# Will this change to a Trainium2 kernel pass its check?

The kernel runs 3 model parts in a row (fnetl, yuan, dsdec) on the 8 cores of one Trainium2 chip. It is written with Tile and Bass and kept as a source tree under src/, which a build step joins into one file. The check builds it, runs it in the instruction-level simulator with the race detector on, and compares the outputs with a reference. The source before the change passes.

## The change

~~~diff
--- a/src/common/exchange.py
+++ b/src/common/exchange.py
@@ -12,6 +12,8 @@
     return Part(src, dst, dict(repeat="R p f -> S p R f"))
 def scatter(src, dst):
     return Part(src, dst, dict(rearrange="R p S f -> S p R f"))
+def scatter_tokens(src, dst):
+    return Part(src, dst, dict(rearrange="R (S b) c -> S (b R) c"))
 def scatter_rows(src, dst):
     return Part(src, dst, dict(rearrange="R (S h) c -> S R h c"))
 def to_root(src, dst, slot):
--- a/src/common/plan.py
+++ b/src/common/plan.py
@@ -31,7 +31,6 @@
     "COS2": ("K", 2400, (128, 320), bf),
     "SIN2": ("K", 3040, (128, 320), bf),
     "M3": ("K", 3680, (128, 128), bf),
-    "M3S": ("K", 3936, (128, 64), bf),
     "STAT": ("K", 4064, (128, 64), f32),
     "LNR": ("K", 4320, (128, 160), f32),
     "GCR": ("K", 4960, (3, 512), bf),
@@ -125,8 +124,9 @@
     "HID3": ("W9", 1344, (128, 6, 24), bf),
     "Y2R0": ("W11", 0, (128, 1024), bf),
     "Y2R1": ("W11", 2048, (128, 1024), bf),
-    "QS": ("W13", 0, (128, 8, 36), bf),
-    "GQ": ("W13", 576, (128, 8, 36), bf),
+    "QS": ("OUT", 0, (24, 1224), bf),
+    "GQ": ("OUT", 2464, (24, 1224), bf),
+    "KT": ("W13", 0, (128, 3), bf),
     "GC": ("OUT", 6144, (24, 2, 512), bf),
     "GCT": ("W13", 1152, (128, 2, 4, 24), bf),
     "QB": ("W13", 1920, (128, 4, 24), bf),
--- a/src/dsdec/config.py
+++ b/src/dsdec/config.py
@@ -7,7 +7,8 @@
 HID = 5472 // 8
 FT = [(128 * m, min(128, HID - 128 * m)) for m in range(6)]
 SCALE = 0.072168784
-ROW = 36
+HEAD_ROW = LATENT + TURNED
+ROW = 2 * HEAD_ROW + DOWN
 ALL = ("core_a", "core_b", "hbm")
 SPEC = {
     "dsdec_w_q": (None, ALL),
--- a/src/dsdec/new_token.py
+++ b/src/dsdec/new_token.py
@@ -1,21 +1,34 @@
 from concourse import mybir
 from src.common.layout import cols
-from src.dsdec.config import DOWN, KC, LATENT, MINE
+from src.dsdec.config import B, DOWN, HEAD_ROW, KC, LATENT, MINE
 ACTF, ALU, BF = mybir.ActivationFunctionType, mybir.AluOpType, mybir.dt.bfloat16
-def latent_row(kit, rows_bank):
+FIRST = 7 * DOWN
+def latent_row(kit, first_bank, rest_bank):
     nc, a, pe, act, dve = kit.nc, kit.arena, kit.pe, kit.act, kit.dve
-    rows = a.bank(rows_bank, 576, rows=MINE, dtype=BF)
+    down = a["GQ"][:, 2 * HEAD_ROW :]
+    first, rest = a.bank(first_bank, FIRST, rows=MINE), a.bank(rest_bank, DOWN, rows=MINE)
     for r in range(8):
-        ins = nc.tensor.transpose(rows[:, DOWN * r : DOWN * r + DOWN], a["GQ"][:DOWN, r, 30:33], a["CB"][:DOWN, :DOWN])
+        out = first[:, DOWN * r : DOWN * r + DOWN] if r < 7 else rest
+        ins = nc.tensor.matmul(out, a["CB"][:B, r:B:8], down, start=True, stop=True)
     pe.hold(nc.scalar, pe.tick(ins))
-    total, log, rate = (a["STAT"][:MINE, 48 + j : 49 + j] for j in range(3))
-    act.tick(nc.scalar.activation(a["DR"][:MINE, :LATENT], rows[:, :LATENT], ACTF.Square, accum_out=total))
-    act.chain()
-    act.tick(nc.scalar.activation(log, total, ACTF.Ln, bias=a["EPS"][:MINE], scale=1.0 / LATENT))
+    total, log, rate = a["STAT"][:MINE, 48:50], a["STAT"][:MINE, 50:51], a["STAT"][:MINE, 51:52]
+    pieces = ((slice(0, FIRST), first), (slice(FIRST, LATENT), rest[:, : LATENT - FIRST]))
+    for j, (at, piece) in enumerate(pieces):
+        act.tick(nc.scalar.activation(a["DR"][:MINE, at], piece, ACTF.Square, accum_out=total[:, j : j + 1]))
+    act.hold(nc.vector)
+    dve.hold(nc.scalar, dve.tick(nc.vector.tensor_reduce(rate, total, mybir.AxisListType.X, ALU.add)))
+    act.tick(nc.scalar.activation(log, rate, ACTF.Ln, bias=a["EPS"][:MINE], scale=1.0 / LATENT))
     act.chain()
     act.hold(nc.vector, act.tick(nc.scalar.activation(rate, log, ACTF.Exp, scale=-0.5)))
-    lat = a["LNB"][:MINE, :]
-    return dve.tick(nc.vector.scalar_tensor_tensor(lat, rows[:, :LATENT], rate, a["GCR"][:, :], ALU.mult, ALU.mult))
+    for at, piece in pieces:
+        ins = nc.vector.scalar_tensor_tensor(a["LNB"][:MINE, at], piece, rate, a["GCR"][:, at], ALU.mult, ALU.mult)
+    return dve.tick(ins)
+def key_column(kit, bank):
+    nc, a, pe, dve = kit.nc, kit.arena, kit.pe, kit.dve
+    out = a.bank(bank, B, rows=64, dtype=BF)
+    key = a["GQ"][:, 2 * HEAD_ROW + DOWN - 64 :]
+    pe.hold(nc.vector, pe.tick(nc.tensor.transpose(out, key, a["CB"][:B, :B])))
+    return dve.tick(nc.vector.tensor_copy(a["KT"][:64, :], out[:, 7:B:8]))
 def turned(kit, made, turned_bank, key_bank):
     nc, a, pe, dve = kit.nc, kit.arena, kit.pe, kit.dve
     dve.hold(nc.tensor, made)
@@ -23,7 +36,7 @@
     for k in range(KC):
         nc.tensor.transpose(out[:, 4 * k : 4 * k + 3], a["LNB"][:MINE, cols(k)], a["CB"][:MINE, :MINE])
     key = a.bank(key_bank, MINE, rows=64)
-    ins = nc.tensor.matmul(key, a["M3S"][:DOWN, :], a["GQ"][:DOWN, 7, 30:33], start=True, stop=True)
+    ins = nc.tensor.matmul(key, a["M3"][:64, 0:64], a["KT"][:64, :], start=True, stop=True)
     pe.hold(nc.vector, pe.tick(ins))
     nc.vector.tensor_copy(a["LNT"][:, 0:KC, :], out.rearrange("p (k b) -> p k b", b=4)[:, :, 0:3])
     return dve.tick(nc.vector.tensor_copy(a["LNT"][:64, KC, :], key))
--- a/src/dsdec/stage_attend.py
+++ b/src/dsdec/stage_attend.py
@@ -1,9 +1,26 @@
 from concourse import mybir
 from src.common.constants import BLOCKS
 from src.dsdec import new_token
-from src.dsdec.config import KC, MINE, TILES
+from src.dsdec.config import B, HEAD_ROW, KC, MINE, TILES
 ACTF, ALU, AX, BF = mybir.ActivationFunctionType, mybir.AluOpType, mybir.AxisListType, mybir.dt.bfloat16
 ROWS = 96
+def place_queries(kit, banks):
+    nc, a, pe, act, dve = kit.nc, kit.arena, kit.pe, kit.act, kit.dve
+    out = []
+    for head in range(2):
+        turned = a.bank(banks[head], (KC + 1) * B, dtype=BF).rearrange("p (k t) -> p k t", t=B)
+        for k in range(KC + 1):
+            rows = 128 if k < KC else 64
+            first = HEAD_ROW * head + 128 * k
+            ins = nc.tensor.transpose(turned[:rows, k, :], a["GQ"][:, first : first + rows], a["CB"][:B, :B])
+        line, engine = (act, nc.scalar) if head else (dve, nc.vector)
+        copy = nc.scalar.copy if head else nc.vector.tensor_copy
+        pe.hold(engine, pe.tick(ins))
+        place = a["QP"][:, :, :, 0:16].rearrange("p k b (r h) -> p k b r h", h=2)[:, :, :, :, head]
+        copy(place[:, 0:KC], turned[:, 0:KC, :].rearrange("p k (b r) -> p k b r", b=MINE))
+        last = copy(place[:64, KC], turned[:64, KC, :].rearrange("p (b r) -> p b r", b=MINE))
+        out.append((line, line.tick(last)))
+    return out
 def scores(kit, half):
     nc, a = kit.nc, kit.arena
     cols = slice(512 * half, 512 * half + 512)
@@ -77,12 +94,12 @@
     nc, a, pe, act, dve = kit.nc, kit.arena, kit.pe, kit.act, kit.dve
     with kit.section("dsdec_attend") as s:
         kit.warm(s, 4, 1)
-        got = a["GQ"][:, :, 0:30].rearrange("p r (k h) -> p k r h", h=2)
-        queries = a["QP"][:, :, :, 0:16].rearrange("p k b (r h) -> p (k b) r h", h=2)
-        placed = dve.tick(nc.vector.tensor_copy(queries, got))
-        row = new_token.latent_row(kit, 5)
-        kit.stream.feed(until="WU3", after=(pe, pe.n))
-        dve.hold(nc.tensor, placed)
+        placed = place_queries(kit, (0, 1))
+        row = new_token.latent_row(kit, 5, 6)
+        new_token.key_column(kit, 7)
+        kit.stream.feed(until="WD3", after=(pe, pe.n))
+        for line, count in placed:
+            line.hold(nc.tensor, count)
         counts = [scores(kit, 0)]
         turned = new_token.turned(kit, row, 7, 3)
         counts.append(scores(kit, 1))
@@ -94,8 +111,8 @@
         act.tick(nc.scalar.mul(a["CTX"][:ROWS, :], a.bank(6, 512, rows=ROWS), rate))
         s.ends(act, a["CTX"])
         s.last()
-        s.ends(pe, *a.get("QP", "LATT", "ROTT", "GQ", "CB", "LNB", "M3S", "LNT", "PR", "PD", "PRT", "LAT"))
-        s.ends(act, *a.get("DR", "STAT", "EPS", "PR", "PRT"))
-        s.ends(dve, *a.get("GQ", "QP", "LNB", "GCR", "LNT", "STAT", "PR", "PD", "PRT", "CB"))
+        s.ends(pe, *a.get("QP", "LATT", "ROTT", "GQ", "CB", "LNB", "M3", "KT", "LNT", "PR", "PD", "PRT", "LAT"))
+        s.ends(act, *a.get("QP", "DR", "STAT", "EPS", "PR", "PRT"))
+        s.ends(dve, *a.get("QP", "KT", "LNB", "GCR", "LNT", "STAT", "PR", "PD", "PRT", "CB"))
         s.ends_all(pe, act, dve)
 
--- a/src/dsdec/stage_cache.py
+++ b/src/dsdec/stage_cache.py
@@ -1,7 +1,6 @@
 from concourse import mybir
 from src.common.constants import IDENT, TURN_D
 from src.common.layout import cols
-from src.common.stream import Load
 from src.dsdec.config import KC, TILES
 ALU, BF = mybir.AluOpType, mybir.dt.bfloat16
 def turn_tiles(kit, banks, jobs):
@@ -22,24 +21,18 @@
 def prepare_weights(kit):
     nc, a, pe, act, dve = kit.nc, kit.arena, kit.pe, kit.act, kit.dve
     with kit.section("dsdec_prepare") as s:
-        nc.vector.memset(a["M3S"][:], 0.0)
         nc.vector.memset(a["QP"][:], 0.0)
-        dve.tick(nc.vector.memset(a["QS"][:], 0.0))
-        s.ends(dve, a["QS"])
         turn = nc.vector.tensor_scalar_mul(a["M3"][:64, 64:128], a["CB"][:64, TURN_D : TURN_D + 64], a["TURN3"][:64, 1:2])
         dve.tick(turn)
         dve.chain()
         m3, cos = a["M3"][:64, 0:64], a["TURN3"][:64, 0:1]
-        rotation = nc.vector.scalar_tensor_tensor(m3, a["CB"][:64, IDENT : IDENT + 64], cos, a["M3"][:64, 64:128], ALU.mult, ALU.add)
-        dve.hold(nc.scalar, dve.tick(rotation))
-        kit.stream.aside(nc.scalar, [Load("M3S", a["M3S"], a["M3S"][8:72, :], m3)])
-        s.at(kit.stream.side, kit.stream.side_count, (a["M3"],))
+        dve.tick(nc.vector.scalar_tensor_tensor(m3, a["CB"][:64, IDENT : IDENT + 64], cos, a["M3"][:64, 64:128], ALU.mult, ALU.add))
         jobs = [(a["WUKT"][:, h, :], [a["WUK"][:, k, 128 * h : 128 * h + 128] for k in range(KC)], 128) for h in range(2)]
         turn_tiles(kit, (0, 1, 2, 3), jobs + sequence_jobs(kit, 0))
         s.last()
         s.ends(pe, *a.get("WUK", "LAT", "ROT", "CB"))
         s.ends(act, *a.get("WUKT", "LATT", "ROTT"))
-        s.ends(dve, *a.get("WUKT", "LATT", "ROTT", "QP", "M3", "M3S", "TURN3"))
+        s.ends(dve, *a.get("WUKT", "LATT", "ROTT", "QP", "M3", "TURN3"))
         s.ends_all(pe, act, dve)
 def sequence_jobs(kit, b):
     a, jobs = kit.arena, []
--- a/src/dsdec/stage_enter.py
+++ b/src/dsdec/stage_enter.py
@@ -14,7 +14,7 @@
             x = a["X3T"][:, half * part : half * part + half, :]
             line.tick(copy(x, total.rearrange("p (m t) -> p m t", m=half)))
             s.ends(line, a["X3T"])
-        kit.stream.feed(16.5, after=(pe, pe.n))
+        kit.stream.feed(32.5, after=(pe, pe.n))
         s.last()
         s.ends(pe, a["CB"])
         s.ends_all(pe, act, dve)
--- a/src/dsdec/stage_ffn.py
+++ b/src/dsdec/stage_ffn.py
@@ -9,7 +9,6 @@
         ident, total = a["CB"][:, :128], a.bank(0, KD * B)
         nc.tensor.matmul(total, ident, a["X3T"][:], start=True, stop=False)
         kit.warm(s, 5, 4)
-        kit.stream.feed(until="WD3", after=(pe, pe.n))
         dve.tick(zero_tail(nc.vector, a["HID3"]))
         for r in range(8):
             ins = nc.tensor.matmul(total, ident, a["GO"][:, r, :], start=False, stop=r == 7)
@@ -42,7 +41,6 @@
             made = dve.tick(nc.vector.tensor_tensor(a["HID3"][:rows, m, :], a["SG3"][:rows, m, :], factor, MULT))
         s.ends(pe, a["H3T"])
         dve.hold(nc.tensor, made)
-        kit.stream.hold(nc.tensor, "WD3")
         for part in range(2):
             out = a.bank(3 + part, KD // 2 * B).rearrange("p (m t) -> p m t", m=KD // 2)
             for m in range(KD // 2):
--- a/src/dsdec/stage_queries.py
+++ b/src/dsdec/stage_queries.py
@@ -1,13 +1,7 @@
 from concourse import mybir
 from src.dsdec import small_norm
-from src.dsdec.config import B, DOWN, KC, KD, SCALE
+from src.dsdec.config import B, DOWN, HEAD_ROW, KD, LATENT, SCALE
 ACTF = mybir.ActivationFunctionType
-def contract(kit, out, weights, first, count, moving):
-    for k in range(KD):
-        ins = kit.nc.tensor.matmul(out, weights[:, k, first : first + count], moving[:, k, :], start=k == 0, stop=k == KD - 1)
-    return ins
-def by_owner(block, b=3):
-    return block.rearrange("p k (s b) -> p k s b", b=b)
 def run(kit):
     nc, a, pe, act, dve = kit.nc, kit.arena, kit.pe, kit.act, kit.dve
     with kit.section("dsdec_queries") as s:
@@ -16,31 +10,33 @@
         dve.hold(nc.tensor, small_norm.run(kit, x3, "dsdec_g_a", a.bank(7, B), squared=squared))
         heads = a.bank(0, 4 * B).rearrange("p (j t) -> p j t", j=4)
         for j, (first, count) in enumerate(((0, 128), (192, 128), (128, 64), (320, 64))):
-            ins = contract(kit, heads[:count, j, :], a["WQ3"], first, count, h)
+            for k in range(KD):
+                w = a["WQ3"][:, k, first : first + count]
+                ins = nc.tensor.matmul(heads[:count, j, :], w, h[:, k, :], start=k == 0, stop=k == KD - 1)
         pe.hold(nc.scalar, pe.tick(ins))
         nc.scalar.copy(a["QB"][:, 0:2, :], heads[:, 0:2, :])
         raw = act.tick(nc.scalar.copy(a["QB"][:64, 2:4, :], heads[:64, 2:4, :]))
-        down = a.bank(1, B, rows=DOWN)
-        pe.hold(nc.vector, pe.tick(contract(kit, down, a["WKV"], 0, DOWN, h)))
-        dve.tick(nc.vector.tensor_copy(a["QS"][:DOWN, :, 30:33], down.rearrange("p (s b) -> p s b", b=3)))
+        down = a.bank(1, DOWN, rows=B)
+        for k in range(KD):
+            ins = nc.tensor.matmul(down, h[:, k, :], a["WKV"][:, k, :], start=k == 0, stop=k == KD - 1)
+        pe.hold(nc.vector, pe.tick(ins))
+        row = a["QS"]
+        dve.tick(nc.vector.tensor_copy(row[:, 2 * HEAD_ROW :], down))
         act.hold(nc.tensor, raw)
         for head in range(2):
-            latent = a.bank(2 + head, KC * B).rearrange("p (k t) -> p k t", k=KC)
-            for k in range(KC):
-                ins = nc.tensor.matmul(latent[:, k, :], a["WUKT"][:, head, 128 * k : 128 * k + 128], a["QB"][:, head, :], start=True, stop=True)
+            latent = a.bank(2 + head, LATENT, rows=B)
+            ins = nc.tensor.matmul(latent, a["QB"][:, head, :], a["WUKT"][:, head, :], start=True, stop=True)
             line, engine = (dve, nc.vector) if head else (act, nc.scalar)
             scaled = nc.vector.tensor_scalar_mul if head else nc.scalar.mul
             pe.hold(engine, pe.tick(ins))
-            out = a["QS"][:, :, 0:24].rearrange("p s (k b h) -> p k s b h", k=KC, h=2)[:, :, :, :, head]
-            line.tick(scaled(out, by_owner(latent), SCALE))
-        turned = a.bank(4, 2 * B, rows=64).rearrange("p (h t) -> p h t", h=2)
+            line.tick(scaled(row[:, HEAD_ROW * head : HEAD_ROW * head + LATENT], latent, SCALE))
+        turned = a.bank(4, 128, rows=B).rearrange("p (h e) -> p h e", h=2)
         for head in range(2):
-            ins = nc.tensor.matmul(turned[:, head, :], a["M3"][:64, 0:64], a["QB"][:64, 2 + head, :], start=True, stop=True)
+            ins = nc.tensor.matmul(turned[:, head, :], a["QB"][:64, 2 + head, :], a["M3"][:64, 0:64], start=True, stop=True)
         pe.hold(nc.scalar, pe.tick(ins))
-        out = a["QS"][:64, :, 24:30].rearrange("p s (b h) -> p h s b", h=2)
-        act.tick(nc.scalar.mul(out, by_owner(turned), SCALE))
-        s.ends(act, a["QS"])
-        s.ends(dve, a["QS"])
+        act.tick(nc.scalar.mul(row[:, : 2 * HEAD_ROW].rearrange("p (h c) -> p h c", h=2)[:, :, LATENT:], turned, SCALE))
+        s.ends(act, row)
+        s.ends(dve, row)
         s.last()
         s.ends(pe, *a.get("SQ3", "ONES_B", "H3T", "WQ3", "WKV", "WUKT", "QB", "M3"))
         s.ends(act, *a.get("X3T", "SQ3", "LNR", "EPS", "QB"))
--- a/src/schedule.py
+++ b/src/schedule.py
@@ -1,5 +1,5 @@
 from concourse import mybir
-from src.common.exchange import gather, scatter, scatter_rows, to_root
+from src.common.exchange import gather, scatter, scatter_rows, scatter_tokens, to_root
 from src.common.kit import Kit
 from src.dsdec import config as dsdec_config
 from src.dsdec import loads as dsdec_loads
@@ -59,7 +59,7 @@
     stage_cache.turn_sequence(kit, 2)
     stage_enter.run(kit)
     stage_queries.run(kit)
-    send(scatter(a["QS"][:], a["GQ"][:]))
+    send(scatter_tokens(a["QS"][:], a["GQ"][:]))
     stage_finish.run(kit)
     stage_attend.run(kit)
     send(*(scatter_rows(a["CTX"][32 * b : 32 * b + 16, :], a["GC"][8 * b : 8 * b + 8]) for b in range(3)))
~~~

## Review

The diff moves QS and GQ into the region OUT, adds KT in W13 and drops M3S from K. Starting from the plan.py hunk: how large are the regions OUT and W13, and which other tiles in the first 80 lines share them with QS, GQ and KT?

~~~text
$ cat -n src/common/plan.py | sed -n '1,80p'
1	from concourse import mybir
2	bf, f32 = mybir.dt.bfloat16, mybir.dt.float32
3	REGIONS = {
4	    "K": 7552,
5	    "A": 44032,
6	    "B": 32768,
7	    "C": 24576,
8	    "D": 16384,
9	    "F": 27648,
10	    "H": 12288,
11	    "OUT": 10240,
12	    "IN": 10240,
13	    "W1": 2560,
14	    "W2": 6144,
15	    "W6": 4864,
16	    "W7": 1280,
17	    "W8": 1280,
18	    "W9": 1664,
19	    "W11": 4096,
20	    "W12": 768,
21	    "W13": 2304,
22	}
23	PLACES = {
24	    "CB": ("K", 0, (128, 640), bf),
25	    "ONES_B": ("K", 1280, (128, 128), bf),
26	    "IDF": ("K", 1536, (128, 128), f32),
27	    "VECB": ("K", 2048, (128, 108), bf),
28	    "YGA": ("K", 2272, (128, 16), f32),
29	    "EPS": ("K", 2336, (128, 1), f32),
30	    "TURN3": ("K", 2368, (128, 2), bf),
31	    "COS2": ("K", 2400, (128, 320), bf),
32	    "SIN2": ("K", 3040, (128, 320), bf),
33	    "M3": ("K", 3680, (128, 128), bf),
34	    "M3S": ("K", 3936, (128, 64), bf),
35	    "STAT": ("K", 4064, (128, 64), f32),
36	    "LNR": ("K", 4320, (128, 160), f32),
37	    "GCR": ("K", 4960, (3, 512), bf),
38	    "QP": ("K", 5984, (128, 5, 3, 32), bf),
39	    "MASK": ("K", 7488, (128, 1), f32),
40	    "ZERO": ("K", 6976, (128, 256), bf),
41	    "X": ("A", 0, (128, 5, 1024), bf),
42	    "CD": ("A", 10240, (128, 8, 1024), bf),
43	    "SD": ("A", 26624, (128, 8, 1024), bf),
44	    "CT": ("C", 0, (128, 2, 640), bf),
45	    "X1R": ("C", 0, (128, 8, 80), f32),
46	    "CTT": ("C", 2560, (128, 5, 160), bf),
47	    "PT": ("C", 4160, (128, 8, 2, 80), bf),
48	    "XO": ("C", 6720, (128, 1024), bf),
49	    "TABF": ("C", 8768, (128, 512), f32),
50	    "VECR": ("C", 10816, (128, 128), bf),
51	    "CSN": ("C", 11584, (128, 2, 3, 128), bf),
52	    "Y0R": ("C", 13120, (128, 1024), bf),
53	    "H1": ("C", 15360, (128, 4, 640), bf),
54	    "WU1": ("D", 0, (128, 8, 512), bf),
55	    "WD1": ("D", 8192, (128, 4, 1024), bf),
56	    "FOLD": ("H", 0, (128, 4, 256), bf),
57	    "VS": ("W1", 0, (128, 8, 80), f32),
58	    "CV": ("W2", 0, (128, 8, 80), f32),
59	    "SQ": ("W2", 2560, (128, 8, 80), bf),
60	    "X1B0": ("W2", 3840, (128, 4, 80), bf),
61	    "X1B1": ("W2", 4480, (128, 4, 80), bf),
62	    "VB": ("W7", 0, (128, 8, 80), bf),
63	    "Y0T": ("W8", 0, (128, 8, 80), bf),
64	    "Y0G": ("F", 0, (80, 8, 1024), bf),
65	    "OUT0": ("OUT", 0, (128, 8, 320), bf),
66	    "OUT1": ("OUT", 5120, (128, 8, 320), bf),
67	    "IN0": ("IN", 0, (128, 8, 320), bf),
68	    "IN1": ("IN", 5120, (128, 8, 320), bf),
69	    "WG": ("A", 0, (128, 16, 688), bf),
70	    "WU": ("A", 22016, (128, 16, 688), bf),
71	    "WQ": ("B", 0, (128, 16, 256), bf),
72	    "WK": ("B", 8192, (128, 16, 256), bf),
73	    "WV": ("B", 16384, (128, 16, 256), bf),
74	    "WO": ("B", 24576, (128, 2, 2048), bf),
75	    "WDN": ("C", 0, (128, 6, 2048), bf),
76	    "ZN": ("W12", 0, (128, 8, 40), bf),
77	    "GZ": ("IN", 0, (128, 8, 320), bf),
78	    "GZC": ("IN", 5120, (128, 8, 320), bf),
79	    "PTT": ("D", 0, (128, 2, 3, 320), bf),
80	    "V": ("D", 3840, (128, 3, 256), bf),
~~~

Lines 4-21 give OUT 10240 bytes and W13 2304, and lines 65-66 put OUT0 and OUT1 in OUT; later tiles were not shown. From the same diff hunk: which remaining tiles lie in OUT and W13 beside QS, GQ and KT?

~~~text
$ cat -n src/common/plan.py | sed -n '81,158p'
81	    "P": ("D", 5376, (128, 2, 3, 320), bf),
82	    "QK": ("D", 9216, (128, 4, 320), bf),
83	    "AB": ("D", 11776, (128, 2, 2, 320), bf),
84	    "MIX": ("D", 14336, (128, 2, 320), bf),
85	    "X2": ("W1", 0, (128, 16, 40), f32),
86	    "HT": ("W2", 0, (128, 16, 40), f32),
87	    "SQ2": ("W2", 2560, (128, 16, 40), bf),
88	    "H2T0": ("W2", 3840, (128, 8, 40), bf),
89	    "H2T1": ("W2", 4480, (128, 8, 40), bf),
90	    "HID": ("W6", 0, (128, 6, 320), bf),
91	    "SG": ("W9", 0, (128, 2, 320), bf),
92	    "Y1T": ("W8", 0, (128, 16, 40), bf),
93	    "Y1R": ("W11", 0, (128, 2048), bf),
94	    "XM": ("W11", 0, (128, 16, 24), bf),
95	    "P24": ("W7", 0, (128, 2, 8, 24), bf),
96	    "WG3": ("A", 0, (128, 16, 684), bf),
97	    "WU3": ("A", 21888, (128, 16, 684), bf),
98	    "LATT": ("B", 0, (128, 4, 3, 1024), bf),
99	    "ROTT": ("B", 24576, (128, 3, 1024), bf),
100	    "WQ3": ("D", 0, (128, 16, 384), bf),
101	    "WKV": ("D", 12288, (128, 16, 72), bf),
102	    "LAT": ("F", 0, (128, 3, 8, 512), bf),
103	    "ROT": ("F", 24576, (128, 3, 8, 64), bf),
104	    "WUK": ("H", 0, (128, 4, 256), bf),
105	    "WUV": ("H", 2048, (128, 4, 256), bf),
106	    "WUKT": ("B", 30720, (128, 2, 512), bf),
107	    "WO3": ("H", 4096, (128, 2, 2048), bf),
108	    "GX0": ("W2", 0, (128, 8, 192), bf),
109	    "GX1": ("W2", 3072, (128, 8, 192), bf),
110	    "X3T": ("W12", 0, (128, 16, 24), bf),
111	    "GO": ("OUT", 0, (128, 8, 384), bf),
112	    "X4": ("W1", 0, (128, 16, 24), f32),
113	    "HT3": ("W2", 0, (128, 16, 24), f32),
114	    "DR": ("W2", 0, (128, 576), f32),
115	    "SQ3": ("W2", 2560, (128, 16, 24), bf),
116	    "H3T": ("W2", 3840, (128, 16, 24), bf),
117	    "PR": ("W6", 0, (128, 1040), bf),
118	    "PRT": ("W6", 2080, (128, 9, 96), bf),
119	    "CTX": ("W6", 3808, (128, 512), bf),
120	    "OS": ("W7", 0, (128, 16, 24), bf),
121	    "Y2T": ("W8", 0, (128, 16, 24), bf),
122	    "SG3": ("W9", 0, (128, 6, 24), f32),
123	    "FS0": ("W9", 576, (128, 8, 24), bf),
124	    "FS1": ("W9", 960, (128, 8, 24), bf),
125	    "HID3": ("W9", 1344, (128, 6, 24), bf),
126	    "Y2R0": ("W11", 0, (128, 1024), bf),
127	    "Y2R1": ("W11", 2048, (128, 1024), bf),
128	    "QS": ("W13", 0, (128, 8, 36), bf),
129	    "GQ": ("W13", 576, (128, 8, 36), bf),
130	    "GC": ("OUT", 6144, (24, 2, 512), bf),
131	    "GCT": ("W13", 1152, (128, 2, 4, 24), bf),
132	    "QB": ("W13", 1920, (128, 4, 24), bf),
133	    "MX3": ("W13", 2112, (128, 2, 24), bf),
134	    "LNT": ("W13", 2208, (128, 5, 3), bf),
135	    "PD": ("W13", 2240, (128, 3), bf),
136	    "LNB": ("D", 14592, (128, 512), bf),
137	}
~~~

Lines 4-21 of plan.py give the sizes of OUT and W13, not who is live when. The diff changes the QS send in src/schedule.py to scatter_tokens and moves stream feeds in the stages of src/dsdec: in what order do the stages and sends run around stage_queries, and what uses OUT tiles before them?

~~~text
$ cat -n src/schedule.py | sed -n '1,80p'
1	from concourse import mybir
2	from src.common.exchange import gather, scatter, scatter_rows, to_root
3	from src.common.kit import Kit
4	from src.dsdec import config as dsdec_config
5	from src.dsdec import loads as dsdec_loads
6	from src.dsdec import stage_attend, stage_cache, stage_enter, stage_out, stage_queries
7	from src.dsdec import stage_ffn as dsdec_ffn
8	from src.dsdec import stage_finish as dsdec_finish
9	from src.fnetl import config as fnetl_config
10	from src.fnetl import loads as fnetl_loads
11	from src.fnetl import stage_ffn, stage_norm, stage_rows
12	from src.yuan import config as yuan_config
13	from src.yuan import loads as yuan_loads
14	from src.yuan import prepare, stage_attention, stage_finish
15	from src.yuan import stage_ffn as yuan_ffn
16	from src.yuan import stage_norm as yuan_norm
17	def spec():
18	    return {**fnetl_config.SPEC, **yuan_config.SPEC, **dsdec_config.SPEC}
19	def flat(t):
20	    return t[:].rearrange("p m t -> p (m t)")
21	def run(tc, ins, outs):
22	    kit = Kit(tc, ins, outs)
23	    kit.stream.plan(fnetl_loads.plan(kit), yuan_loads.plan(kit), dsdec_loads.plan(kit))
24	    fnetl(kit)
25	    yuan(kit)
26	    dsdec(kit)
27	    assert not kit.stream.pending, kit.stream.pending[0].key
28	def gather_halves(kit, name):
29	    kit.exchange.send(*(gather(flat(kit.arena[f"{name}{part}"]), kit.arena[f"IN{part}"][:]) for part in range(2)))
30	def scatter_parts(kit):
31	    kit.exchange.send(*(scatter(kit.arena[f"OUT{part}"][:], kit.arena[f"IN{part}"][:]) for part in range(2)))
32	def store(kit, out, rows):
33	    for _ in kit.exchange.on_root([mybir.EngineType.SP]):
34	        kit.nc.sync.dma_start(out, rows, max_dma_last_dim=2048)
35	def fnetl(kit):
36	    stage_rows.run(kit, kit.nc.scalar.partition_id())
37	    gather_halves(kit, "X1B")
38	    stage_ffn.run(kit)
39	    scatter_parts(kit)
40	    stage_norm.run(kit)
41	def yuan(kit):
42	    a, send = kit.arena, kit.exchange.send
43	    send(gather(flat(a["ZN"]), a["GZ"][:]), to_root(a["Y0R"][:80, :], a["Y0G"][:], lambda r: a["Y0G"][:, r, :]))
44	    prepare.turn_angles(kit, 0)
45	    prepare.zero_short_block(kit)
46	    stage_attention.run(kit)
47	    store(kit, kit.outs[0][:, :].rearrange("(r p) f -> p r f", r=8), a["Y0G"][:])
48	    scatter_parts(kit)
49	    yuan_norm.run(kit)
50	    gather_halves(kit, "H2T")
51	    yuan_ffn.run(kit)
52	    last_rows = [gather(a["P24"][:, part].rearrange("p m t -> p (m t)"), a[f"GX{part}"][:]) for part in range(2)]
53	    rows = [scatter(a[f"OUT{part}"][:], a[f"IN{part}"][:]) for part in range(2)]
54	    send(*last_rows, *rows)
55	def dsdec(kit):
56	    nc, a, send = kit.nc, kit.arena, kit.exchange.send
57	    stage_cache.prepare_weights(kit)
58	    stage_cache.turn_sequence(kit, 1)
59	    stage_cache.turn_sequence(kit, 2)
60	    stage_enter.run(kit)
61	    stage_queries.run(kit)
62	    send(scatter(a["QS"][:], a["GQ"][:]))
63	    stage_finish.run(kit)
64	    stage_attend.run(kit)
65	    send(*(scatter_rows(a["CTX"][32 * b : 32 * b + 16, :], a["GC"][8 * b : 8 * b + 8]) for b in range(3)))
66	    stage_out.run(kit)
67	    y1 = nc.dram_tensor("y1_rows", [320, 2048], mybir.dt.bfloat16)
68	    send(gather(flat(a["OS"]), a["GO"][:]), to_root(a["Y1R"][:40, :], y1[:, :], lambda r: y1[40 * r : 40 * r + 40, :]))
69	    dsdec_ffn.run(kit)
70	    send(*(to_root(flat(a[f"FS{part}"]), a[f"IN{part}"][:], lambda r, part=part: a[f"IN{part}"][:, r, 0:192]) for part in range(2)))
71	    store(kit, kit.outs[1][:, :], y1[:, :])
72	    dsdec_finish.run(kit)
73	    for part in range(2):
74	        cols = slice(1024 * part, 1024 * part + 1024)
75	        nc.sync.dma_start(kit.outs[2][:, cols], a[f"Y2R{part}"][:24, :])
~~~

Schedule lines 53-68 put the OUT0 and OUT1 scatter before stage_queries and GC, GO after; plan.py 111, 130 place GO and GC in OUT, and 131, 134, 135 place GCT, LNT, PD in W13. The diff uses act.hold(nc.vector) without a count: how do tick, hold and chain count and wait?

~~~text
$ cat -n src/common/lines.py | sed -n '1,60p'
1	class Line:
2	    def __init__(self, tc, engine, name):
3	        self.engine = engine
4	        self.sem = tc.alloc_semaphore(f"line_{name}")
5	        self.n = 0
6	    def tick(self, instruction):
7	        instruction.then_inc(self.sem, 1)
8	        self.n += 1
9	        return self.n
10	    def hold(self, engine, count=None):
11	        engine.wait_ge(self.sem, self.n if count is None else count)
12	    def chain(self):
13	        self.engine.wait_ge(self.sem, self.n)
~~~

Lines 6-12 show hold waits for the current count or a given earlier count. In the diff turned holds the count row, made before the KT copy of key_column. From the hunk of stage_attend.py: does scores, between key_column and turned, add a wait, and which banks are in use?

~~~text
$ cat -n src/dsdec/stage_attend.py | sed -n '1,80p'
1	from concourse import mybir
2	from src.common.constants import BLOCKS
3	from src.dsdec import new_token
4	from src.dsdec.config import KC, MINE, TILES
5	ACTF, ALU, AX, BF = mybir.ActivationFunctionType, mybir.AluOpType, mybir.AxisListType, mybir.dt.bfloat16
6	ROWS = 96
7	def scores(kit, half):
8	    nc, a = kit.nc, kit.arena
9	    cols = slice(512 * half, 512 * half + 512)
10	    for k in range(KC + 1):
11	        for b in range(MINE):
12	            q, keys = (a["QP"][:, k, b, :], a["LATT"][:, k, b, cols]) if k < KC else (a["QP"][:64, k, b, :], a["ROTT"][:64, b, cols])
13	            out = a.bank(half, 512)[32 * b : 32 * b + 32, :]
14	            ins = nc.tensor.matmul(out, q, keys, start=k == 0, stop=k == KC)
15	    return kit.pe.tick(ins)
16	def new_score(kit):
17	    nc, a, pe = kit.nc, kit.arena, kit.pe
18	    for b in range(MINE):
19	        for k in range(KC + 1):
20	            rows = 128 if k < KC else 64
21	            out = a.bank(2, 1)[32 * b : 32 * b + 32, :]
22	            ins = nc.tensor.matmul(out, a["QP"][:rows, k, b, :], a["LNT"][:rows, k, b : b + 1], start=k == 0, stop=k == KC)
23	    return pe.tick(ins)
24	def softmax(kit, counts):
25	    nc, a, pe, act, dve = kit.nc, kit.arena, kit.pe, kit.act, kit.dve
26	    stat = a["STAT"]
27	    top, total = stat[:ROWS, 16:19], stat[:ROWS, 24:27]
28	    low, whole, rate = (stat[:ROWS, 32 + j : 33 + j] for j in range(3))
29	    banks = [a.bank(0, 512, rows=ROWS), a.bank(1, 512, rows=ROWS), a.bank(2, 1, rows=ROWS)]
30	    for i, bank in enumerate(banks):
31	        pe.hold(nc.vector, counts[i])
32	        dve.tick(nc.vector.tensor_reduce(top[:, i : i + 1], bank, AX.X, ALU.max))
33	    dve.chain()
34	    dve.hold(nc.scalar, dve.tick(nc.vector.tensor_reduce(low, top, AX.X, ALU.max, negate=True)))
35	    done = []
36	    for i, bank in enumerate(banks):
37	        cols = slice(512 * i, 512 * i + 512) if i < 2 else slice(1024, 1025)
38	        ins = nc.scalar.activation(a["PR"][:ROWS, cols], bank, ACTF.Exp, bias=low, accum_out=total[:, i : i + 1])
39	        done.append(act.tick(ins))
40	    act.hold(nc.vector, done[2])
41	    dve.tick(nc.vector.tensor_reduce(whole, total, AX.X, ALU.add))
42	    dve.chain()
43	    dve.tick(nc.vector.reciprocal(rate, whole))
44	    fresh = dve.tick(nc.vector.tensor_scalar_mul(a["PD"][:ROWS, :], a["CB"][:ROWS, BLOCKS : BLOCKS + 3], a["PR"][:ROWS, 1024:1025]))
45	    return done, fresh, rate
46	def context(kit, done, fresh):
47	    nc, a, pe, act, dve = kit.nc, kit.arena, kit.pe, kit.act, kit.dve
48	    ident, prt = a["CB"], a["PRT"]
49	    moved = []
50	    for half in range(2):
51	        act.hold(nc.tensor, done[half])
52	        turned = a.bank(3 + half, 4 * ROWS, dtype=BF)
53	        for t in range(4):
54	            at = 128 * (4 * half + t)
55	            ins = nc.tensor.transpose(turned[:, ROWS * t : ROWS * t + ROWS], a["PR"][:ROWS, at : at + 128], ident[:ROWS, :ROWS])
56	        line, engine = (act, nc.scalar) if half else (dve, nc.vector)
57	        copy = nc.scalar.copy if half else nc.vector.tensor_copy
58	        pe.hold(engine, pe.tick(ins))
59	        moved.append((line, line.tick(copy(prt[:, 4 * half : 4 * half + 4, :].rearrange("p t r -> p (t r)"), turned))))
60	    dve.hold(nc.tensor, fresh)
61	    last = a.bank(5, ROWS, rows=MINE, dtype=BF)
62	    pe.hold(nc.vector, pe.tick(nc.tensor.transpose(last, a["PD"][:ROWS, :], ident[:ROWS, :ROWS])))
63	    moved.append((dve, dve.tick(nc.vector.tensor_copy(prt[:MINE, TILES, :], last))))
64	    for t in range(TILES + 1):
65	        if t % 4 == 0:
66	            line, count = moved[t // 4]
67	            line.hold(nc.tensor, count)
68	        for b in range(MINE):
69	            out = a.bank(6, 512)[32 * b : 32 * b + 32, :]
70	            if t < TILES:
71	                p, lat = prt[:, t, 32 * b : 32 * b + 32], a["LAT"][:, b, t, :]
72	            else:
73	                p, lat = prt[:MINE, t, 32 * b : 32 * b + 32], a["LNB"][:MINE, :]
74	            ins = nc.tensor.matmul(out, p, lat, start=t == 0, stop=t == TILES)
75	    return pe.tick(ins)
76	def run(kit):
77	    nc, a, pe, act, dve = kit.nc, kit.arena, kit.pe, kit.act, kit.dve
78	    with kit.section("dsdec_attend") as s:
79	        kit.warm(s, 4, 1)
80	        got = a["GQ"][:, :, 0:30].rearrange("p r (k h) -> p k r h", h=2)
~~~

Lines 7-15 show scores adds matmuls and one tick, with no wait; lines 52 and 61 give banks 3, 4, 5. From the same diff: in new_token.py as it stands, which count does turned wait for before it writes bank 7 and reads the key, and is any later DVE wait present?

~~~text
$ cat -n src/dsdec/new_token.py | sed -n '1,40p'
1	from concourse import mybir
2	from src.common.layout import cols
3	from src.dsdec.config import DOWN, KC, LATENT, MINE
4	ACTF, ALU, BF = mybir.ActivationFunctionType, mybir.AluOpType, mybir.dt.bfloat16
5	def latent_row(kit, rows_bank):
6	    nc, a, pe, act, dve = kit.nc, kit.arena, kit.pe, kit.act, kit.dve
7	    rows = a.bank(rows_bank, 576, rows=MINE, dtype=BF)
8	    for r in range(8):
9	        ins = nc.tensor.transpose(rows[:, DOWN * r : DOWN * r + DOWN], a["GQ"][:DOWN, r, 30:33], a["CB"][:DOWN, :DOWN])
10	    pe.hold(nc.scalar, pe.tick(ins))
11	    total, log, rate = (a["STAT"][:MINE, 48 + j : 49 + j] for j in range(3))
12	    act.tick(nc.scalar.activation(a["DR"][:MINE, :LATENT], rows[:, :LATENT], ACTF.Square, accum_out=total))
13	    act.chain()
14	    act.tick(nc.scalar.activation(log, total, ACTF.Ln, bias=a["EPS"][:MINE], scale=1.0 / LATENT))
15	    act.chain()
16	    act.hold(nc.vector, act.tick(nc.scalar.activation(rate, log, ACTF.Exp, scale=-0.5)))
17	    lat = a["LNB"][:MINE, :]
18	    return dve.tick(nc.vector.scalar_tensor_tensor(lat, rows[:, :LATENT], rate, a["GCR"][:, :], ALU.mult, ALU.mult))
19	def turned(kit, made, turned_bank, key_bank):
20	    nc, a, pe, dve = kit.nc, kit.arena, kit.pe, kit.dve
21	    dve.hold(nc.tensor, made)
22	    out = a.bank(turned_bank, 4 * KC, dtype=BF)
23	    for k in range(KC):
24	        nc.tensor.transpose(out[:, 4 * k : 4 * k + 3], a["LNB"][:MINE, cols(k)], a["CB"][:MINE, :MINE])
25	    key = a.bank(key_bank, MINE, rows=64)
26	    ins = nc.tensor.matmul(key, a["M3S"][:DOWN, :], a["GQ"][:DOWN, 7, 30:33], start=True, stop=True)
27	    pe.hold(nc.vector, pe.tick(ins))
28	    nc.vector.tensor_copy(a["LNT"][:, 0:KC, :], out.rearrange("p (k b) -> p k b", b=4)[:, :, 0:3])
29	    return dve.tick(nc.vector.tensor_copy(a["LNT"][:64, KC, :], key))
~~~

Line 21 of new_token.py waits only for the count made, so no wait for the later KT copy of the diff appears there. The diff also drops the WD3 wait and feeds earlier: where in src are feed, hold and warm defined, and where does WD3 appear?

~~~text
$ grep -rnE 'WD3|WU3|def (feed|hold|aside|warm|section|ends|ends_all|last|at|send|scatter|bank)\b' src
src/common/section.py:13:    def ends(self, line, *tensors):
src/common/section.py:15:    def ends_all(self, *lines):
src/common/section.py:18:    def at(self, sem, value, tensors):
src/common/section.py:20:    def last(self):
src/common/kit.py:18:    def section(self, name):
src/common/kit.py:20:    def warm(self, s, bank, microseconds):
src/common/arena.py:30:    def bank(self, i, cols, *, rows=128, at=0, dtype=mybir.dt.float32):
src/common/lines.py:10:    def hold(self, engine, count=None):
src/common/stream.py:21:    def feed(self, size=None, *, until=None, after=None):
src/common/stream.py:30:    def aside(self, engine, loads):
src/common/stream.py:47:    def hold(self, engine, *keys):
src/common/plan.py:97:    "WU3": ("A", 21888, (128, 16, 684), bf),
src/common/exchange.py:13:def scatter(src, dst):
src/common/exchange.py:22:    def send(self, *parts):
src/dsdec/stage_ffn.py:12:        kit.stream.feed(until="WD3", after=(pe, pe.n))
src/dsdec/stage_ffn.py:28:            outs = (gate[:count, m, :], "WG3"), (up[up_from : up_from + count, m, :], "WU3")
src/dsdec/stage_ffn.py:45:        kit.stream.hold(nc.tensor, "WD3")
src/dsdec/stage_ffn.py:58:        s.ends(pe, *a.get("X3T", "GO", "CB", "SQ3", "ONES_B", "WG3", "WU3", "HID3", "WDN"))
src/dsdec/stage_attend.py:84:        kit.stream.feed(until="WU3", after=(pe, pe.n))
src/dsdec/loads.py:25:    gate, up = layout.load(kit, "WG3", "dsdec_w_gate", 4), layout.load(kit, "WU3", "dsdec_w_up", 4)
src/dsdec/loads.py:29:    out += [Load("WD3", wd, wd[:, k, :], src[128 * k : 128 * k + 128, :]) for k in range(5)]
src/dsdec/loads.py:30:    return out + [Load("WD3", wd, wd[: HID - 640, 5, :], src[640:HID, :])]
~~~

Following the semaphores of the hold in turned: which files in lib/concourse decide whether an access without a covering wait is reported as a race?

~~~text
$ grep -rnE '[Rr]ace.?[Dd]etect|happens.?before|vector.?clock|data race' lib/concourse
(library or docs, not printed)
~~~

The first grep put feed and hold at src/common/stream.py 21 and 47 and warm at kit.py 20; the second pointed to lib/concourse/race_detector.pyi line 112. From the feed in the diff: does feed put a wait on the tensor engine, and can the dropped WD3 wait matter?

~~~text
$ cat -n src/common/stream.py | sed -n '1,65p'
1	from collections import namedtuple
2	RING = 12
3	Load = namedtuple("Load", "key target dst src")
4	Ticket = namedtuple("Ticket", "section sem value")
5	def kilobytes(load):
6	    return load.dst.free_nbytes() / 1024
7	class Stream:
8	    def __init__(self, tc):
9	        self.nc = tc.nc
10	        self.sems = [tc.alloc_semaphore(f"stream_{i}") for i in range(RING)]
11	        self.counts = [0] * RING
12	        self.turn = 0
13	        self.section = None
14	        self.pending, self.tickets = [], {}
15	        self.side, self.side_count = tc.alloc_semaphore("stream_side"), 0
16	    def enter(self, section):
17	        self.section, self.counts, self.side_count = section, [0] * RING, 0
18	    def plan(self, *lists):
19	        for loads in lists:
20	            self.pending += loads
21	    def feed(self, size=None, *, until=None, after=None):
22	        if after:
23	            after[0].hold(self.nc.sync, after[1])
24	        if until:
25	            size = sum(map(kilobytes, self.pending[: 1 + max(i for i, x in enumerate(self.pending) if x.key == until)]))
26	        while self.pending and size >= kilobytes(self.pending[0]) - 0.01:
27	            load = self.pending.pop(0)
28	            size -= kilobytes(load)
29	            self.start(load)
30	    def aside(self, engine, loads):
31	        for load in loads:
32	            engine.dma_start(load.dst, load.src).then_inc(self.side, 16)
33	        self.side_count += 16 * len(loads)
34	        for load in loads:
35	            self.section.at(self.side, self.side_count, (load.target,))
36	            self.tickets[load.key] = [Ticket(self.section, self.side, self.side_count)]
37	    def start(self, load):
38	        engine = self.nc.sync
39	        i = self.turn % RING
40	        self.turn += 1
41	        if self.counts[i]:
42	            engine.wait_ge(self.sems[i], self.counts[i])
43	        engine.dma_start(load.dst, load.src).then_inc(self.sems[i], 16)
44	        self.counts[i] += 16
45	        self.section.at(self.sems[i], self.counts[i], (load.target,))
46	        self.tickets.setdefault(load.key, []).append(Ticket(self.section, self.sems[i], self.counts[i]))
47	    def hold(self, engine, *keys):
48	        for ticket in (t for key in keys for t in self.tickets[key]):
49	            if ticket.section is self.section:
50	                engine.wait_ge(ticket.sem, ticket.value)
~~~

From the result of the second grep: does the detector judge the KT read by clocks carried through semaphores, or by simulated times that happen to fit?

~~~text
$ cat -n lib/concourse/race_detector.pyi | sed -n '100,179p'
(library or docs, not printed)
~~~

Stream lines 21-29 place waits on nc.sync, none on the tensor engine; lines 48-50 wait within one section alone. The stub lines do not say how an access such as the KT read is compared, so clocks or times stays unshown there. From send in the diff: what orders QS and GQ with other users of OUT?

~~~text
$ cat -n src/common/exchange.py | sed -n '1,75p'
1	from typing import NamedTuple
2	from concourse import mybir
3	from concourse.libnrt import PhysicalAddress, get_dma_mask_from_physical, logical_to_physical_core_id
4	CORES = [list(range(8))]
5	ARMS = 128
6	class Part(NamedTuple):
7	    src: object
8	    dst: object
9	    form: dict
10	    slot: object = None
11	def gather(src, dst):
12	    return Part(src, dst, dict(repeat="R p f -> S p R f"))
13	def scatter(src, dst):
14	    return Part(src, dst, dict(rearrange="R p S f -> S p R f"))
15	def scatter_rows(src, dst):
16	    return Part(src, dst, dict(rearrange="R (S h) c -> S R h c"))
17	def to_root(src, dst, slot):
18	    return Part(src, dst, {}, slot)
19	class Exchange:
20	    def __init__(self, tc):
21	        self.tc = tc
22	    def send(self, *parts):
23	        outs = [part.dst for part in parts]
24	        with self.tc.collective(replica_groups=CORES, shared_outs=outs, sems=len(outs)) as cc:
25	            waits = []
26	            for part, arrived in zip(parts, cc.sems):
27	                if part.slot:
28	                    self._to_root(cc, arrived, part)
29	                else:
30	                    waits.append((part, arrived, cc.remote_dma_broadcast_einops(part.dst, part.src, remote_sem=arrived, **part.form)))
31	            for part, arrived, step in waits:
32	                cc.wait_inc(arrived, step, acquire=[part.dst])
33	        self.tc.no_sync_barrier()
34	    def _to_root(self, cc, arrived, part):
35	        for arm in self.tc.SwitchCoreId([mybir.EngineType.Pool], n=ARMS):
36	            rank, root = place_of(arm)
37	            engines = get_dma_mask_from_physical(int(arm), root.phys)
38	            cc.remote_dma(part.slot(rank), part.src, remote_sem=arrived, pid=root.pnc, routing_id=root.rid, dma_engine_mask=engines)
39	            if rank == 0:
40	                cc.wait_inc(arrived, sum(masks_to_root(arm)), acquire=[part.dst])
41	    def on_root(self, engines):
42	        for arm in self.tc.SwitchCoreId(engines, n=ARMS):
43	            if place_of(arm)[0] == 0:
44	                yield arm
45	def place_of(arm):
46	    rank = arm.logical % 8
47	    return rank, PhysicalAddress.from_phys(logical_to_physical_core_id(arm.logical - rank, arm.node_id_4))
48	def masks_to_root(arm):
49	    cores = [logical_to_physical_core_id(arm.logical + r, arm.node_id_4) for r in range(8)]
50	    return [get_dma_mask_from_physical(core, int(arm)).bit_count() for core in cores]
~~~

Exchange lines 23-33 make tc.collective with shared_outs and wait_inc acquire the arrival, then no_sync_barrier; reuse of OUT inside tc.collective stays unshown. From s.ends in the diff: does a section order two engines within itself, which would cover KT and bank 7, or only at its edges?

~~~text
$ cat -n src/common/section.py | sed -n '1,40p'
1	class Section:
2	    def __init__(self, kit, name):
3	        self.kit, self.done = kit, {}
4	        self.guard = kit.tc.tile_critical(name=name, done=self.done)
5	    def __enter__(self):
6	        for line in self.kit.lines:
7	            line.n = 0
8	        self.kit.arena.touched.clear()
9	        self.kit.arena.used.clear()
10	        self.kit.stream.enter(self)
11	        self.guard.__enter__()
12	        return self
13	    def ends(self, line, *tensors):
14	        self.at(line.sem, line.n, tensors)
15	    def ends_all(self, *lines):
16	        for line in lines:
17	            self.ends(line, *(self.kit.arena.banks[i] for i in sorted(self.kit.arena.touched)))
18	    def at(self, sem, value, tensors):
19	        self.done.setdefault((sem, value), []).extend(t[:] for t in tensors)
20	    def last(self):
21	        for line in self.kit.lines:
22	            if line.n:
23	                line.chain()
24	                line.tick(line.engine.nop())
25	                self.at(line.sem, line.n, ())
26	    def __exit__(self, *exc):
27	        listed = {t.name for tensors in self.done.values() for t in tensors}
28	        missing = {name for name in self.kit.arena.used if self.kit.arena.placed[name].name not in listed}
29	        assert exc[0] or not missing, f"done= leaves out {sorted(missing)}: the section would drain"
30	        for line in self.kit.lines:
31	            assert exc[0] or not line.n or (line.sem, line.n) in self.done, "last() is missing"
32	        return self.guard.__exit__(*exc)
~~~

Section lines 4-19 show one tile_critical, counts reset at entry and releases listed at done; they add no wait between two engines inside it. Line 21 of new_token.py therefore remains the deciding wait. Does the check report the unguarded KT read or the reuse of bank 7?

## Verdict

1. The change adds key_column: PE transposes the key into bank 7, DVE copies it to KT, and turned multiplies KT by M3. Before, line 26 of new_token.py read GQ and M3S directly.
2. In the section, latent_row returns row, a DVE count. The copy into KT ticks afterwards, as row + 1, and the diff discards that count.
3. stage_attend passes row to turned; line 21 waits for made alone, and lines.py 10-11 wait until that count is reached. The placed counts are earlier. scores (lines 7-15) has no wait, and stream.feed waits on nc.sync (lines 22-23). Section lines 5-16 add none inside.
4. So two accesses lack order: the matmul reads KT while DVE may still write it, and the transposes of turned overwrite bank 7 while DVE may still read it. Simulated timing likely lets the copy finish first, but a detector that follows semaphores likely reports it.
5. QS takes OUT bytes 0-2448, GQ 2464-4912, over OUT0 and GO; GC starts at 6144. Within OUT they do not overlap each other. Reuse across cores rests on tc.collective (exchange.py 24), unread: open, weighed lower.
6. WD3: stream.py 49-50 waits within one section, so the dropped wait would do nothing after the move; the section edge likely orders it. The 32.5 feed and the einops form of scatter_tokens stay open.
7. Banks 0 and 1 are held by both placed counts before scores. Step 4 weighs most.

Forecast: data race.

## The check

~~~text
tile_stack_fnetl_yuan_dsdec.py: 41 modules, 1797 lines
E   concourse.bass_interp.WorkerRaceCondition: Worker process crashed during simulation: 1 (exit code 1), 2 (exit code 1), 3 (exit code 1), 4 (exit code 1), 5 (exit code 1), 6 (exit code 1), 7 (exit code 1), 8 (exit code 1)
E   Worker 1 raised bass_rust.PsumBankConflict: PSUM bank conflict (core 0): DVE READ(bank7) and the earlier PE WRITE(bank7) both use PSUM bank 7, partitions 0-31, and nothing orders them: the earlier instruction is PE instruction #1462 and engine DVE is only synchronized with PE instructions through #1445. Two engines may not access one 2048-byte PSUM bank within the same 32-partition quadrant at the same time, reads included and whether or not their bytes overlap (here partitions 0-127 on PE and 0-63 on DVE): the bank is one single-ported RAM per partition and the hardware does not arbitrate. On trn2 the NEFF runs to completion and NRT reports TRAINIUM_NC_ERROR_TYPE_PSUM_COLLISION (NRT_EXEC_COMPLETED_WITH_ERR, code 1004), a colliding read can return corrupted data and a colliding Activation or DVE write is mostly dropped; measured for every pairing of a PE write, an Activation read or write and a DVE read or write in one block, clean across quadrants and across banks. Order the two with a semaphore wait, or put them on different banks. (neuron-cc's scheduler fences such pairs, in a
E   Prior Instruction I-2934 :  PE Matmult out=[dt.bfloat16@bank7_set+4:[[1024, 128], [1, 3]]] in=[dt.bfloat16@timed_kernel/CB_167_set:[[640, 3], [1, 3]], dt.bfloat16@timed_kernel/LNB_2901_set+128:[[512, 3], [1, 128]]] start_tensor_calc=True stop_tensor_calc=True is_transpose=True tile_size=(32, 128) tile_position=(0, 0)  layer=timed_kernel
E   Current Instruction I-2907 : DVE TensorCopy wait:S[line_pe]>=149 out=[dt.bfloat16@timed_kernel/KT_2906_set:[[3, 64], [1, 3]]] in=[dt.bfloat16@bank7_set+7:[[1024, 64], [8, 3]]]  update:S[line_dve]++1 layer=timed_kernel
E   Prior WRITE AP: PhysicalAccessPattern(ap=[[1024, 128], [1, 1]], offset=7, dtype=dt.bfloat16, dynamic_ap_info=None, memref='bank7', memsetref='bank7_set', shape_register=None, bass_ap=None)
E   Current READ AP: PhysicalAccessPattern(ap=[[1024, 64], [8, 3]], offset=7, dtype=dt.bfloat16, dynamic_ap_info=None, memref='bank7', memsetref='bank7_set', shape_register=None, bass_ap=None)
E   Prior Instruction Traceback:
E     File "test_sim_stack_fnetl_yuan_dsdec.py", line 1161, in test_tile_stack_fnetl_yuan_dsdec
E       _rtest()
E     File "test_sim_stack_fnetl_yuan_dsdec.py", line 867, in test_tile_stack_fnetl_yuan_dsdec
E       _ret = tile_stack_fnetl_yuan_dsdec_kernel(tc, ins, outs)
E     File "src/main.py:5, in tile_stack_fnetl_yuan_dsdec_kernel
E       schedule__run(tc, ins, outs)
E     File "src/schedule.py:26, in schedule__run
E       schedule__dsdec(kit)
E     File "src/schedule.py:64, in schedule__dsdec
E       dsdec_stage_attend__run(kit)
E     File "src/dsdec/stage_attend.py:104, in dsdec_stage_attend__run
E       turned = dsdec_new_token__turned(kit, row, 7, 3)
E     File "src/dsdec/new_token.py:37, in dsdec_new_token__turned
E       nc.tensor.transpose(out[:, 4 * k : 4 * k + 3], a["LNB"][:dsdec_config__MINE, common_layout__cols(k)], a["CB"][:dsdec_config__MINE, :dsdec_config__MINE])
E   Current Instruction Traceback:
E     File "test_sim_stack_fnetl_yuan_dsdec.py", line 1161, in test_tile_stack_fnetl_yuan_dsdec
E       _rtest()
E     File "test_sim_stack_fnetl_yuan_dsdec.py", line 867, in test_tile_stack_fnetl_yuan_dsdec
E       _ret = tile_stack_fnetl_yuan_dsdec_kernel(tc, ins, outs)
E     File "src/main.py:5, in tile_stack_fnetl_yuan_dsdec_kernel
E       schedule__run(tc, ins, outs)
E     File "src/schedule.py:26, in schedule__run
E       schedule__dsdec(kit)
E     File "src/schedule.py:64, in schedule__dsdec
E       dsdec_stage_attend__run(kit)
E     File "src/dsdec/stage_attend.py:99, in dsdec_stage_attend__run
E       dsdec_new_token__key_column(kit, 7)
E     File "src/dsdec/new_token.py:31, in dsdec_new_token__key_column
E       return dve.tick(nc.vector.tensor_copy(a["KT"][:64, :], out[:, 7:dsdec_config__B:8]))
E   (The other workers' errors are in this exception's `raised`, and on stderr.)
1 failed
~~~

## Finding the cause

The check answered with PsumBankConflict on bank 7, between the DVE copy into KT and a PE transpose of turned. Does making turned wait for the count that key_column returns order both?

The message names the DVE TensorCopy I-2907 that reads bank 7 into KT (new_token.py line 31) and the PE transpose I-2934 that writes bank 7 (new_token.py line 37), with nothing ordering them. In stage_attend.py, latent_row returns row, the DVE count of the LNB write. key_column, called at line 99, then ticks its copy as row + 1, but its returned count is thrown away. turned at line 104 gets row, and its dve.hold waits for row alone, so PE may start the transposes into bank 7 before the copy has read it. The matmul that reads KT lacks the same wait. The change set this off by adding key_column in bank 7 after row while passing row on unchanged. The later count covers the LNB write too, because DVE ticks in order.

~~~diff
--- a/src/dsdec/stage_attend.py
+++ b/src/dsdec/stage_attend.py
@@ -95,8 +95,8 @@
     with kit.section("dsdec_attend") as s:
         kit.warm(s, 4, 1)
         placed = place_queries(kit, (0, 1))
-        row = new_token.latent_row(kit, 5, 6)
-        new_token.key_column(kit, 7)
+        new_token.latent_row(kit, 5, 6)
+        row = new_token.key_column(kit, 7)
         kit.stream.feed(until="WD3", after=(pe, pe.n))
         for line, count in placed:
             line.hold(nc.tensor, count)
~~~

The conflict on bank 7 should be gone, since PE waits for row + 1 before the transposes and the KT matmul. The check likely passes; a second fault elsewhere, such as the reuse of OUT or the earlier feeds, is less likely.

~~~text
tile_stack_fnetl_yuan_dsdec.py: 41 modules, 1797 lines
Relative error of output 0 in the simulator: 2.731e-03
Relative error of output 1 in the simulator: 6.265e-03
Relative error of output 2 in the simulator: 7.225e-03
1 passed
~~~

## Why

In src/dsdec/new_token.py the change adds key_column, where PE transposes the key into bank 7 and DVE copies it into KT. That copy ticks line_dve once after row, the count latent_row returns, but turned still waited for row alone. Its PE transposes therefore had no order with the copy's read of bank 7. The check reported that pair as PsumBankConflict, within WorkerRaceCondition. Passing key_column's count to turned made the check pass. That wait also covers the matmul's read of KT, which the message does not name, so the runs do not isolate it as a second fault.

To carry away: the wait in turned held when its count was that of the last DVE instruction issued before it, the LNB write originally and the KT copy in the passing version, and failed when it stopped short of that copy.

Read before the verdict: src/common/plan.py:1-80, src/common/plan.py:81-158, src/schedule.py:1-80, src/common/lines.py:1-60, src/dsdec/stage_attend.py:1-80, src/dsdec/new_token.py:1-40, src/common/stream.py:1-65, lib/concourse/race_detector.pyi:100-179, src/common/exchange.py:1-75, src/common/section.py:1-40.
